# Will this change to a Trainium2 kernel pass its check?

The kernel runs 3 model parts in a row (ditxl, bertb, codegen350) on the 8 cores of one Trainium2 chip. It is written with Tile and Bass and kept as a source tree under src/, which a build step joins into one file. The check builds it, runs it in the instruction-level simulator with the race detector on, and compares the outputs with a reference. The source before the change passes.

## The change

~~~diff
--- a/src/ditxl/layer.py
+++ b/src/ditxl/layer.py
@@ -22,52 +22,51 @@
         p.table(ACT.Silu)
         p.stream.pump("d.in")
         s.cols = Columns(p, "d", loads.columns(p, s.ins), p.stream)
-        p.stream.pump("d.keys")
     def first_norm(self):
         p, s, b = self.p, self.s, self.b
         s.h = p.arena("d.h")
         qkv.prepare(p, s)
         mod.silu(p, s, b["mod"])
         p.table(ACT.Sqrt)
-        mod.send(p, "a", mod.multiply(p, s, "a", b["mod"]), "act")
+        partial = mod.multiply(p, s, "a", b["mod"])
+        one, two = norm_in.Group(p, s, 0, 1, FIRST_GROUP), norm_in.Group(p, s, 1, 2, SECOND_GROUP)
+        sums, squares = norm_in.passes(p, 1)
+        norm_in.stats(p, 0)
+        sums()
+        norm_in.apply(p, 0, "dve")
+        mod.send(p, "a", partial)
         p.stream.behind(p.arena("d.mine_a"))
         p.stream.pump("d.second")
-        mm.warm(p, WARM, 6)
-        one, three = norm_in.Group(p, s, 0, 1, FIRST_GROUP), norm_in.Group(p, s, 1, 2, SECOND_GROUP)
-        sums, squares = norm_in.passes(p, 1)
-        norm_in.stats(p, 0)
-        norm_in.stats(p, 2, [0])
-        sums()
-        norm_in.apply(p, 0, "dve")
         squares()
-        norm_in.stats(p, 2, [1, 2])
+        norm_in.stats(p, 2)
+        mm.warm(p, WARM, 3)
+        one.turn(0, range(K))
         s.cols.turn(b["mod"].bf())
         mod.bias(p, s)
-        one.turn(0, range(K))
-        mm.warm(p, WARM, 3)
+        mm.warm(p, WARM, 4)
+        for t in (2, 1):
+            norm_in.apply(p, t, "dve")
+            two.turn(t, range(8))
         mod.add(p, s, "a")
-        one.take(range(5))
+        one.take((0, 5, 1, 6, 2, 7, 3, 8, 4))
+        s.products = qkv.FirstHalf(p, s, b["first"])
+        s.products.add(slice(0, 128), (0, 5, 1, 6, 2, 7, 3, 8, 4))
         for t in (1, 2):
-            norm_in.apply(p, t, "dve")
-        one.take(range(5, K))
-        s.products = qkv.FirstHalf(p, s, b["first"])
-        s.products.add(slice(0, 128), range(5), 0, K - 1)
-        for t in (1, 2):
-            three.turn(t, range(8))
-        s.products.add(slice(0, 128), range(5, K), 0, K - 1)
-        for t in (1, 2):
-            three.turn(t, [8])
-        norm_in.stats(p, 3)
-        three.take((0, 4, 1, 5, 2, 6, 3, 7, 8))
+            two.turn(t, [8])
+        norm_in.stats(p, 3, [0, 1])
+        two.take((0, 4, 1, 5, 2, 6, 3, 7, 8))
     def qkv(self):
         p, s, b = self.p, self.s, self.b
-        s.products.add(slice(128, 384), (0, 4, 1, 5, 2, 6, 3, 7, 8), 0, 8)
+        s.products.add(slice(128, 384), (0, 4, 1, 5, 2, 6, 3, 7, 8))
+        sums, squares = norm_in.passes(p, 4)
+        norm_in.stats(p, 3, [2])
+        sums()
         norm_in.apply(p, 3, "pool")
-        norm_in.stats(p, 4)
-        norm_in.apply(p, 4, "act")
+        squares()
         norm_in.stats(p, 5)
         s.products.store()
-        norm_in.apply(p, 5, "dve")
+        for t in (4, 5):
+            norm_in.apply(p, t, "dve")
         norm_in.turn(p, s, 3, 3, b["turn"], ("dve", "act"))
         qkv.keys_and_queries(p, s, 0, 1, b["qkv"])
         mod.send(p, "b", mod.multiply(p, s, "b", b["mod_b"]))
--- a/src/ditxl/loads.py
+++ b/src/ditxl/loads.py
@@ -36,9 +36,8 @@
     down = DOWN_STEP * 128
     w_up = [whole(f"w_up{n}", tiled(i["w_up"][:, n * up : (n + 1) * up]), 3) for n in range(HTILES // UP_STEP)]
     w_down = [whole(f"w_down{n}", tiled(i["w_down"][:, n * down : (n + 1) * down]), 6) for n in range(K // DOWN_STEP)]
-    p.side.plan("d.in", [mod_a[0], lambda: mod.cond(p, i), x[0]])
-    p.stream.plan("d.in", mod_a[1:] + x[1:3])
-    p.stream.plan("d.keys", [w_k, w_q])
+    p.side.plan("d.in", [x[0], mod_a[0], lambda: mod.cond(p, i)])
+    p.stream.plan("d.in", mod_a[1:] + x[1:3] + [w_k, w_q])
     p.stream.plan("d.second", x[3:] + [w_v, b_v] + modulation("b", 2) + w_o + [x_own] + w_up[:3])
     p.stream.plan("d.qkv", [whole("b_o", i["b_o"][:].unsqueeze(0))] + w_up[3:] + modulation("c", 4))
     p.stream.plan("d.oproj", w_down)
--- a/src/ditxl/plan.py
+++ b/src/ditxl/plan.py
@@ -49,7 +49,7 @@
 SBUF |= {f"prob{h}": ((128, T // 128, T), BF, "d.attn", "d.attn") for h in range(MINE)}
 SBUF |= {f"xin{t}": ((128, D), BF, "d.in", "d.in" if t < 3 else "d.qkv") for t in range(T // 128)}
 SBUF |= {f"stats{t}": ((128, STATS), F32, "d.in", "d.in" if t < 3 else "d.qkv") for t in range(T // 128)}
-SBUF["junk"] = ((128, D), BF, "d.in", "d.in")
+SBUF["junk"] = ((128, D), BF, "d.in", "d.qkv")
 SBUF |= {n: ((128, K, WIDE), BF, "d.in", "d.attn") for n in ("w_q", "w_k", "w_v")}
 SBUF |= {f"w_o{i}": ((128, K, D // 3), BF, "d.in", "d.oproj") for i in range(3)}
 SBUF |= {f"w_up{i}": ((128, K, UP_STEP * 128), BF, "d.in" if i < 3 else "d.qkv", "d.up") for i in range(HTILES // UP_STEP)}
--- a/src/ditxl/qkv.py
+++ b/src/ditxl/qkv.py
@@ -36,11 +36,11 @@
     def __init__(self, p, s, banks):
         self.p, self.s = p, s
         self.acc = {(name, h): banks.f32() for h in range(MINE) for name in ("w_k", "w_q")}
-    def add(self, cut, ks, first, last):
+    def add(self, cut, ks):
         for k in ks:
             for (name, h), bank in self.acc.items():
                 w = self.p.arena("d." + name)[:, k, h * HD : (h + 1) * HD]
-                self.p.nc.tensor.matmul(bank[:HD, cut], lhsT=w, rhs=self.s.h[:, k, cut], start=k == first, stop=k == last, skip_group_check=True)
+                self.p.nc.tensor.matmul(bank[:HD, cut], lhsT=w, rhs=self.s.h[:, k, cut], start=k == ks[0], stop=k == ks[-1], skip_group_check=True)
     def store(self):
         for (name, h), bank in self.acc.items():
             (store_keys if name == "w_k" else store_queries)(self.p, self.s, bank, h, 0)
~~~

## Review

The diff extends the tile junk to d.qkv and changes the callers of norm_in.passes, stats and apply. Which lines of src/ place, write or read junk, and where are the passes, stats, apply and Group names defined?

~~~text
$ grep -rnE 'junk|def (passes|stats|apply|turn|take|prepare|warm|send|multiply|pump|plan|behind|table)\b|class (Group|Columns|Arena|Stream)' src
src/ditxl/norm_in.py:9:def stats(p, t, parts=range(PARTS)):
src/ditxl/norm_in.py:15:def passes(p, t):
src/ditxl/norm_in.py:17:    return norm.passes(p, scratch, x[:], p.arena("d.junk")[:], 128, D, p.eps6[:])
src/ditxl/norm_in.py:18:def apply(p, t, engine):
src/ditxl/norm_in.py:22:class Group:
src/ditxl/norm_in.py:32:    def turn(self, t, ks):
src/ditxl/norm_in.py:36:    def take(self, ks):
src/ditxl/norm_in.py:41:def turn(p, s, first, count, banks, engines):
src/ditxl/attn.py:113:def send(p):
src/ditxl/plan.py:52:SBUF["junk"] = ((128, D), BF, "d.in", "d.in")
src/ditxl/mod.py:23:def multiply(p, s, part, banks):
src/ditxl/mod.py:32:def send(p, part, sums, engine="dve"):
src/ditxl/loads.py:15:def plan(p, i):
src/ditxl/qkv.py:5:def prepare(p, s):
src/common/mm.py:6:def warm(p, bank, count):
src/common/prog.py:14:    def table(self, func):
src/common/turn.py:1:def turn(p, bank, src, rows, tiles):
src/common/norm.py:8:def passes(p, scratch, x, junk, rows, width, eps):
src/common/norm.py:11:        act(junk, x, ACT.Identity, accum_out=col(4))
src/common/norm.py:14:        act(junk, x, ACT.Square, bias=col(5), accum_out=col(6))
src/common/arena.py:13:class Arena:
src/common/arena.py:56:    def take(self):
src/common/stream.py:1:class Stream:
src/common/stream.py:6:    def plan(self, phase, loads):
src/common/stream.py:8:    def pump(self, phase):
src/common/stream.py:13:    def behind(self, source):
src/common/lanes.py:36:    def turn(self):
src/common/columns.py:1:class Columns:
src/common/columns.py:15:    def turn(self, bank):
src/common/gather.py:13:    def send(self, own, after):
src/bertb/attn.py:15:def turn(p, h, turns):
src/bertb/loads.py:12:def plan(p, i):
src/bertb/qkv.py:6:def prepare(p, s):
src/codegen350/attn.py:33:def turn(p, n, bank, last):
src/codegen350/loads.py:8:def plan(p, i):
~~~

The grep put junk at src/ditxl/plan.py line 52 and in norm_in.passes, and showed stats, passes, apply and Group in src/ditxl/norm_in.py. What do these functions read and write?

~~~text
$ cat -n src/ditxl/norm_in.py | sed -n '1,60p'
1	from src.common import norm
2	from src.common.evac import affine
3	from src.common.prog import BF
4	from src.ditxl import mod
5	from src.ditxl.config import D, K
6	PARTS = 3
7	def _tile(p, t):
8	    return p.arena(f"d.xin{t}"), p.arena(f"d.stats{t}")
9	def stats(p, t, parts=range(PARTS)):
10	    x, scratch = _tile(p, t)
11	    for i in parts:
12	        norm.part(p, scratch, x[:, i * D // PARTS : (i + 1) * D // PARTS], 128, i)
13	        if i == PARTS - 1:
14	            norm.root(p, scratch, 128, PARTS, p.eps6[:])
15	def passes(p, t):
16	    x, scratch = _tile(p, t)
17	    return norm.passes(p, scratch, x[:], p.arena("d.junk")[:], 128, D, p.eps6[:])
18	def apply(p, t, engine):
19	    x, scratch = _tile(p, t)
20	    rstd, shift = norm.finish(p, scratch, 128)
21	    affine(p, x[:], x[:], rstd, shift, engine=engine)
22	class Group:
23	    def __init__(self, p, s, first, count, places):
24	        self.p, self.s, self.first, self.width = p, s, first, count * 128
25	        self.places = {k: (n, i, engine) for n, (bank, ks, engine) in enumerate(places) for i, k in enumerate(ks)}
26	        self.banks, self.tiles = [bank for bank, _, _ in places], {}
27	    def _at(self, k):
28	        n, i, engine = self.places[k]
29	        if n not in self.tiles:
30	            self.tiles[n] = self.p.arena.bank(self.banks[n], (128, 1024), BF)
31	        return self.tiles[n][:, i * self.width : (i + 1) * self.width], engine
32	    def turn(self, t, ks):
33	        at = (t - self.first) * 128
34	        for k in ks:
35	            self.p.nc.tensor.transpose(self._at(k)[0][:, at : at + 128], self.p.arena(f"d.xin{t}")[:, k * 128 : (k + 1) * 128], self.p.ident[:])
36	    def take(self, ks):
37	        at, s = self.first * 128, self.s
38	        for k in ks:
39	            view, engine = self._at(k)
40	            affine(self.p, s.h[:, k, at : at + self.width], view, mod.column(s, 1, k), mod.column(s, 0, k), engine=engine)
41	def turn(p, s, first, count, banks, engines):
42	    for k in range(K):
43	        group = Group(p, s, first, count, [(banks.take(), [k], engines[k % len(engines)])])
44	        for t in range(first, first + count):
45	            group.turn(t, [k])
46	        group.take([k])
~~~

The grep named src/ditxl/plan.py line 52 as the place where junk is listed with a first and a last phase. Which other tiles does the plan list, with what sizes and phases, and which limits or fixed positions does it set?

~~~text
$ cat -n src/ditxl/plan.py | sed -n '1,80p'
1	from src.common.norm import STATS
2	from src.common.prog import BF, F32
3	from src.ditxl.config import D, DOWN_STEP, HD, HTILES, K, MINE, OWN, T, UP_STEP, WIDE
4	SBUF = {
5	    "col_rows": ((128, 128), BF, "d.in", "d.in"),
6	    "cols": ((128, 128), F32, "d.in", "d.out"),
7	    "x_own": ((OWN, D), BF, "d.in", "d.oproj"),
8	    "cond": ((2, 128), BF, "d.in", "d.in"),
9	    "silu": ((128, 2), BF, "d.in", "d.attn"),
10	    "mine_a": ((128, 2 * K), F32, "d.in", "d.in"),
11	    "mod_every_a": ((128, 9, 2 * K), F32, "d.in", "c.out"),
12	    "mod_a": ((128, 2 * K), F32, "d.in", "d.qkv"),
13	    "h": ((128, K, T), BF, "d.in", "d.attn"),
14	    "q": ((128, MINE, T), BF, "d.in", "d.attn"),
15	    "k": ((128, MINE, T), BF, "d.in", "d.attn"),
16	    "v": ((128, T // 128, MINE, HD + 1), BF, "d.in", "d.attn"),
17	    "top": ((128, MINE, T // 128), F32, "d.attn", "d.attn"),
18	    "neg": ((128, MINE, T // 128), BF, "d.attn", "d.attn"),
19	    "rec": ((128, MINE, T // 128, 1), F32, "d.attn", "d.attn"),
20	    "mix": ((128, T // 128, WIDE), BF, "d.attn", "d.attn"),
21	    "mix_own": ((OWN, 8, WIDE), BF, "d.in", "c.out"),
22	    "b_o": ((1, D), BF, "d.qkv", "d.oproj"),
23	    "gate_halves": ((128, 2, K), BF, "d.attn", "d.attn"),
24	    "b_v": ((1, WIDE), BF, "d.in", "d.attn"),
25	    "gate": ((OWN, D), F32, "d.attn", "d.oproj"),
26	    "mixt": ((128, K, OWN), BF, "d.oproj", "d.oproj"),
27	    "x1": ((OWN, D), F32, "d.oproj", "d.down"),
28	    "stats": ((128, STATS), F32, "d.oproj", "d.oproj"),
29	    "normed": ((OWN, D), BF, "d.oproj", "d.oproj"),
30	    "h2": ((128, K, OWN), BF, "d.oproj", "d.up"),
31	    "h2_mate": ((128, K, OWN), BF, "d.in", "c.out"),
32	    "hid": ((128, HTILES, 2 * OWN), BF, "d.up", "d.down"),
33	    "part": ((128, K, OWN), BF, "d.down", "d.out"),
34	    "got": ((128, K, OWN), BF, "d.in", "c.out"),
35	    "gated": ((128, K), F32, "d.up", "d.out"),
36	    "x1t": ((128, K, OWN), F32, "d.up", "d.out"),
37	    "y": ((128, K, OWN), BF, "d.out", "b.oproj"),
38	    "y_next": ((128, 6, OWN // 2), BF, "d.down", "b.oproj"),
39	    "y_rows": ((OWN, D), BF, "d.out", "b.qkv"),
40	}
41	for part in "bc":
42	    SBUF |= {
43	        f"mine_{part}": ((128, 2 * K), F32, "d.in", "d.attn"),
44	        f"mod_every_{part}": ((128, 9, 2 * K), F32, "d.in", "c.out"),
45	        f"mod_{part}": ((128, 2 * K), F32, "d.in", "d.out"),
46	    }
47	for part, first, last in (("a", "d.in", "d.in"), ("b", "d.in", "d.qkv"), ("c", "d.qkv", "d.attn")):
48	    SBUF |= {f"w_mod_{part}{n}": ((128, D), BF, first, last) for n in range(2)} | {f"w_mod_{part}2": ((16, 2 * D), BF, first, last)}
49	SBUF |= {f"prob{h}": ((128, T // 128, T), BF, "d.attn", "d.attn") for h in range(MINE)}
50	SBUF |= {f"xin{t}": ((128, D), BF, "d.in", "d.in" if t < 3 else "d.qkv") for t in range(T // 128)}
51	SBUF |= {f"stats{t}": ((128, STATS), F32, "d.in", "d.in" if t < 3 else "d.qkv") for t in range(T // 128)}
52	SBUF["junk"] = ((128, D), BF, "d.in", "d.in")
53	SBUF |= {n: ((128, K, WIDE), BF, "d.in", "d.attn") for n in ("w_q", "w_k", "w_v")}
54	SBUF |= {f"w_o{i}": ((128, K, D // 3), BF, "d.in", "d.oproj") for i in range(3)}
55	SBUF |= {f"w_up{i}": ((128, K, UP_STEP * 128), BF, "d.in" if i < 3 else "d.qkv", "d.up") for i in range(HTILES // UP_STEP)}
56	SBUF |= {f"w_down{i}": ((128, HTILES, DOWN_STEP * 128), BF, "d.oproj", "d.down") for i in range(K // DOWN_STEP)}
57	BANKS = {
58	    "mod": (7, 6), "first": (4, 5, 6, 7), "turn": (2, 3, 0, 1), "qkv": (4, 5), "mod_b": (7,),
59	    "scores": (0, 2, 4), "mix": (6, 7),
60	    "gate": (0, 1, 2), "oproj": (3, 4, 5), "oturn": (6, 7), "ffn": (0, 1, 2, 3), "out": (4, 5),
61	}
62	WARM, WARM_NORM = 3, 0
63	FIRST_GROUP = ((0, range(0, 5), "act"), (1, range(5, 9), "dve"))
64	SECOND_GROUP = ((2, range(0, 4), "act"), (3, range(4, 8), "dve"), (0, range(8, 9), "act"))
~~~

The grep named class Arena at src/common/arena.py line 13, and the diff reads tiles by p.arena. How does the arena turn a tile's first and last phase into an address, and what does it do when tiles do not fit?

~~~text
$ cat -n src/common/arena.py | sed -n '1,75p'
1	from concourse import mybir
2	from src.common.prog import BF, F32, PSUM
3	LIMIT = 212_000
4	BANK = 2048
5	class Slot:
6	    def __init__(self, shape, dtype, first, last):
7	        self.shape, self.dtype, self.first, self.last = list(shape), dtype, first, last
8	        size = mybir.dt.size(dtype)
9	        for n in shape[1:]:
10	            size *= n
11	        self.size = -(-size // 32) * 32
12	        self.at = None
13	class Arena:
14	    def __init__(self, p, phases, plans):
15	        self.p, self.phases, self.now = p, {n: i for i, n in enumerate(phases)}, 0
16	        self.slots, self.made = {}, {}
17	        for layer, plan in plans.items():
18	            for name, (shape, dtype, first, last) in plan.items():
19	                self.slots[f"{layer}.{name}"] = Slot(shape, dtype, self.phases[first], self.phases[last])
20	        self.gap = self.place()
21	    def place(self):
22	        for gap in range(len(self.phases), 0, -1):
23	            if self.fits(gap):
24	                return gap
25	        raise AssertionError(f"the plan needs more than {LIMIT} bytes of a partition")
26	    def fits(self, enough):
27	        done = []
28	        for slot in sorted(self.slots.values(), key=lambda s: (-s.size, s.first)):
29	            best = None
30	            for at in sorted({0} | {o.at + o.size for o in done}):
31	                shared = [o for o in done if o.at < at + slot.size and at < o.at + o.size]
32	                gap = min([max(slot.first, o.first) - min(slot.last, o.last) for o in shared], default=enough)
33	                if at + slot.size <= LIMIT and gap > 0 and (best is None or min(gap, enough) > best[0]):
34	                    best = (min(gap, enough), at)
35	            if best is None:
36	                return False
37	            slot.at = best[1]
38	            done.append(slot)
39	        return True
40	    def open(self, sbuf, psum):
41	        self.sbuf, self.psum = sbuf, psum
42	    def enter(self, phase):
43	        assert self.phases[phase] >= self.now, phase
44	        self.now = self.phases[phase]
45	    def __call__(self, name):
46	        slot = self.slots[name]
47	        assert slot.first <= self.now <= slot.last, f"{name} is used outside its phases"
48	        if name not in self.made:
49	            self.made[name] = self.sbuf.tile(slot.shape, slot.dtype, name=name.replace(".", "_"), offset=slot.at)
50	        return self.made[name]
51	    def bank(self, i, shape=(128, 512), dtype=F32):
52	        return self.psum.tile(list(shape), dtype, name=f"bank{i}", offset=i * BANK)
53	class Banks:
54	    def __init__(self, p, banks):
55	        self.p, self.banks, self.n = p, tuple(banks), 0
56	    def take(self):
57	        self.n += 1
58	        return self.banks[(self.n - 1) % len(self.banks)]
59	    def f32(self):
60	        return self.p.arena.bank(self.take())
61	    def bf(self):
62	        return self.p.arena.bank(self.take(), (128, 1024), BF)
63	    def pair(self):
64	        return self.p.arena.bank(self.take(), (128, 2, 512))
~~~

The three reads showed bank lists and phases in src/ditxl/plan.py and a greedy placement by size and phase in src/common/arena.py. Open hazards: placement of longer-lived junk, banks 0 to 3 and 4 to 7, statistics order, and queue order. norm_in calls src/common/norm.py: which columns do part, root, passes and finish use, on which engines?

~~~text
$ cat -n src/common/norm.py | sed -n '1,60p'
1	from src.common.prog import ACT, ALU
2	STATS = 64
3	def part(p, scratch, x, rows, i):
4	    p.nc.vector.bn_stats(scratch[:rows, 8 + 6 * i : 14 + 6 * i], x)
5	def root(p, scratch, rows, parts, eps):
6	    p.nc.vector.bn_aggr(scratch[:rows, 0:2], scratch[:rows, 8 : 8 + 6 * parts])
7	    p.nc.scalar.activation(scratch[:rows, 2:3], scratch[:rows, 1:2], ACT.Sqrt, bias=eps[:rows])
8	def passes(p, scratch, x, junk, rows, width, eps):
9	    act, col = p.nc.scalar.activation, lambda i: scratch[:rows, i : i + 1]
10	    def first():
11	        act(junk, x, ACT.Identity, accum_out=col(4))
12	        act(col(5), col(4), ACT.Identity, scale=-1.0 / width)
13	    def second():
14	        act(junk, x, ACT.Square, bias=col(5), accum_out=col(6))
15	        act(col(0), col(4), ACT.Identity, scale=1.0 / width)
16	        act(col(2), col(6), ACT.Sqrt, bias=eps[:rows], scale=1.0 / width)
17	    return first, second
18	def finish(p, scratch, rows):
19	    mean, _, rstd, shift = (scratch[:rows, i : i + 1] for i in range(4))
20	    p.nc.vector.reciprocal(rstd, rstd)
21	    p.nc.vector.scalar_tensor_tensor(shift, mean, -1.0, rstd, ALU.mult, ALU.mult)
22	    return rstd, shift
~~~

The grep named multiply at line 23 and send at line 32 of src/ditxl/mod.py, and the diff moves send and changes its engine from act to dve. Which banks, tiles and queues do silu, multiply, send, add and bias use?

~~~text
$ cat -n src/ditxl/mod.py | sed -n '1,70p'
1	from src.common.evac import affine
2	from src.common.prog import ACT, ALU, AXES, CORES
3	from src.ditxl.config import D, K
4	ROWS = D // CORES
5	HEIGHTS = (128, ROWS - 128)
6	PARTS = {"a": (0, 2), "b": (2, 2), "c": (4, 2)}
7	GAINS = (1, 4)
8	def column(s, i, k):
9	    part = "abc"[i // 2]
10	    at = (i - PARTS[part][0]) * K + k
11	    return s.mod[part][:, at : at + 1]
12	def cond(p, i):
13	    tile = p.arena("d.cond")
14	    p.nc.vector.memset(tile[:], 0.0)
15	    return tile, [(tile[k : k + 1, :rows], i["cond"][:, k * 128 : k * 128 + rows]) for k, rows in enumerate(HEIGHTS)]
16	def silu(p, s, banks):
17	    nc = p.nc
18	    turned = banks.bf()
19	    nc.tensor.transpose(turned[:, :2], p.arena("d.cond")[:], p.ident[:2, :2])
20	    s.silu = p.arena("d.silu")
21	    nc.scalar.activation(s.silu[:], turned[:, :2], ACT.Silu)
22	    s.mod = {}
23	def multiply(p, s, part, banks):
24	    nc, tiles = p.nc, PARTS[part][1] * K
25	    acc = banks.f32()
26	    high, low = [p.arena(f"d.w_mod_{part}{n}") for n in range(2)], p.arena(f"d.w_mod_{part}2")
27	    for k, rows in enumerate(HEIGHTS):
28	        for j in range(tiles):
29	            w = low[:, j * 128 : (j + 1) * 128] if k else high[j // K][:, j % K * 128 : (j % K + 1) * 128]
30	            nc.tensor.matmul(acc[:, j : j + 1], lhsT=w, rhs=s.silu[:rows, k : k + 1], start=k == j == 0, stop=k == 1, skip_group_check=True)
31	    return acc[:, :tiles]
32	def send(p, part, sums, engine="dve"):
33	    own, every = p.arena("d.mine_" + part), p.arena("d.mod_every_" + part)
34	    affine(p, own[:], sums, engine=engine)
35	    p.exchange.broadcast(every[:, :CORES, :], own[:], repeat="R p c -> S p R c")
36	def bias(p, s):
37	    at = s.cols.at["b_mod"]
38	    for part, (first, count) in PARTS.items():
39	        for i in range(first, first + count):
40	            src, n = s.cols.cols[:, at + i * K : at + (i + 1) * K], (i - first) * K
41	            affine(p, p.arena("d.mod_every_" + part)[:, CORES, n : n + K], src, bias=1.0 if i in GAINS else None, engine="dve")
42	def add(p, s, part):
43	    s.mod[part] = p.arena("d.mod_" + part)[:]
44	    p.nc.vector.tensor_reduce(s.mod[part], p.arena("d.mod_every_" + part)[:].rearrange("p r c -> p c r"), AXES.X, ALU.add)
~~~

The diff changes the layer functions in src/ditxl/layer.py around lines 22 to 74. Which phases are entered around first_norm and qkv, and which loads, sends and tiles come before and after the changed lines?

~~~text
$ cat -n src/ditxl/layer.py | sed -n '1,80p'
1	from types import SimpleNamespace
2	from src.common import mm
3	from src.common.arena import Banks
4	from src.common.columns import Columns
5	from src.common.ffn import MATE, OWN, PairFFN
6	from src.common.gather import Rows
7	from src.common.prog import ACT
8	from src.ditxl import attn, loads, mod, norm_in, oproj, qkv, residual
9	from src.ditxl.config import FFN, K, LONG, SPANS
10	from src.ditxl.config import OWN as ROWS
11	from src.ditxl.plan import BANKS, FIRST_GROUP, SECOND_GROUP, WARM, WARM_NORM
12	class Layer:
13	    def __init__(self, p):
14	        self.p = p
15	        self.s = SimpleNamespace(ins={k.removeprefix(LONG): v for k, v in p.ins.items() if k.startswith(LONG)})
16	        self.b = {name: Banks(p, banks) for name, banks in BANKS.items()}
17	        self.s.out = Rows(p, "y0_rows", p.outs[0], ROWS, SPANS)
18	        loads.plan(p, self.s.ins)
19	    def first_loads(self):
20	        p, s = self.p, self.s
21	        p.side.pump("d.in")
22	        p.table(ACT.Silu)
23	        p.stream.pump("d.in")
24	        s.cols = Columns(p, "d", loads.columns(p, s.ins), p.stream)
25	        p.stream.pump("d.keys")
26	    def first_norm(self):
27	        p, s, b = self.p, self.s, self.b
28	        s.h = p.arena("d.h")
29	        qkv.prepare(p, s)
30	        mod.silu(p, s, b["mod"])
31	        p.table(ACT.Sqrt)
32	        mod.send(p, "a", mod.multiply(p, s, "a", b["mod"]), "act")
33	        p.stream.behind(p.arena("d.mine_a"))
34	        p.stream.pump("d.second")
35	        mm.warm(p, WARM, 6)
36	        one, three = norm_in.Group(p, s, 0, 1, FIRST_GROUP), norm_in.Group(p, s, 1, 2, SECOND_GROUP)
37	        sums, squares = norm_in.passes(p, 1)
38	        norm_in.stats(p, 0)
39	        norm_in.stats(p, 2, [0])
40	        sums()
41	        norm_in.apply(p, 0, "dve")
42	        squares()
43	        norm_in.stats(p, 2, [1, 2])
44	        s.cols.turn(b["mod"].bf())
45	        mod.bias(p, s)
46	        one.turn(0, range(K))
47	        mm.warm(p, WARM, 3)
48	        mod.add(p, s, "a")
49	        one.take(range(5))
50	        for t in (1, 2):
51	            norm_in.apply(p, t, "dve")
52	        one.take(range(5, K))
53	        s.products = qkv.FirstHalf(p, s, b["first"])
54	        s.products.add(slice(0, 128), range(5), 0, K - 1)
55	        for t in (1, 2):
56	            three.turn(t, range(8))
57	        s.products.add(slice(0, 128), range(5, K), 0, K - 1)
58	        for t in (1, 2):
59	            three.turn(t, [8])
60	        norm_in.stats(p, 3)
61	        three.take((0, 4, 1, 5, 2, 6, 3, 7, 8))
62	    def qkv(self):
63	        p, s, b = self.p, self.s, self.b
64	        s.products.add(slice(128, 384), (0, 4, 1, 5, 2, 6, 3, 7, 8), 0, 8)
65	        norm_in.apply(p, 3, "pool")
66	        norm_in.stats(p, 4)
67	        norm_in.apply(p, 4, "act")
68	        norm_in.stats(p, 5)
69	        s.products.store()
70	        norm_in.apply(p, 5, "dve")
71	        norm_in.turn(p, s, 3, 3, b["turn"], ("dve", "act"))
72	        qkv.keys_and_queries(p, s, 0, 1, b["qkv"])
73	        mod.send(p, "b", mod.multiply(p, s, "b", b["mod_b"]))
74	    def attention(self):
75	        p, s, b = self.p, self.s, self.b
76	        attn.Attention(p, s, BANKS["scores"], BANKS["mix"]).run()
77	        attn.send(p)
78	        sums = mod.multiply(p, s, "c", b["mod_b"])
79	        mod.add(p, s, "b")
80	        oproj.gate_rows(p, s, b["gate"])
~~~

The reads showed statistics columns 0 to 6 and 8 up in src/common/norm.py, the send through p.exchange in src/ditxl/mod.py, and no phase entries in src/ditxl/layer.py. The diff's junk tile depends on phases through Arena.enter. Where in src/ are phases entered, first_norm and qkv called, and stream created?

~~~text
$ grep -rnE '\.enter\(|Arena\(|first_norm|first_loads|\.qkv\(|Stream\(|exchange =|Exchange\(|"d\.(in|qkv)"|\.behind\(' src
src/ditxl/layer.py:19:    def first_loads(self):
src/ditxl/layer.py:21:        p.side.pump("d.in")
src/ditxl/layer.py:23:        p.stream.pump("d.in")
src/ditxl/layer.py:26:    def first_norm(self):
src/ditxl/layer.py:33:        p.stream.behind(p.arena("d.mine_a"))
src/ditxl/plan.py:5:    "col_rows": ((128, 128), BF, "d.in", "d.in"),
src/ditxl/plan.py:6:    "cols": ((128, 128), F32, "d.in", "d.out"),
src/ditxl/plan.py:7:    "x_own": ((OWN, D), BF, "d.in", "d.oproj"),
src/ditxl/plan.py:8:    "cond": ((2, 128), BF, "d.in", "d.in"),
src/ditxl/plan.py:9:    "silu": ((128, 2), BF, "d.in", "d.attn"),
src/ditxl/plan.py:10:    "mine_a": ((128, 2 * K), F32, "d.in", "d.in"),
src/ditxl/plan.py:11:    "mod_every_a": ((128, 9, 2 * K), F32, "d.in", "c.out"),
src/ditxl/plan.py:12:    "mod_a": ((128, 2 * K), F32, "d.in", "d.qkv"),
src/ditxl/plan.py:13:    "h": ((128, K, T), BF, "d.in", "d.attn"),
src/ditxl/plan.py:14:    "q": ((128, MINE, T), BF, "d.in", "d.attn"),
src/ditxl/plan.py:15:    "k": ((128, MINE, T), BF, "d.in", "d.attn"),
src/ditxl/plan.py:16:    "v": ((128, T // 128, MINE, HD + 1), BF, "d.in", "d.attn"),
src/ditxl/plan.py:21:    "mix_own": ((OWN, 8, WIDE), BF, "d.in", "c.out"),
src/ditxl/plan.py:22:    "b_o": ((1, D), BF, "d.qkv", "d.oproj"),
src/ditxl/plan.py:24:    "b_v": ((1, WIDE), BF, "d.in", "d.attn"),
src/ditxl/plan.py:31:    "h2_mate": ((128, K, OWN), BF, "d.in", "c.out"),
src/ditxl/plan.py:34:    "got": ((128, K, OWN), BF, "d.in", "c.out"),
src/ditxl/plan.py:43:        f"mine_{part}": ((128, 2 * K), F32, "d.in", "d.attn"),
src/ditxl/plan.py:44:        f"mod_every_{part}": ((128, 9, 2 * K), F32, "d.in", "c.out"),
src/ditxl/plan.py:45:        f"mod_{part}": ((128, 2 * K), F32, "d.in", "d.out"),
src/ditxl/plan.py:47:for part, first, last in (("a", "d.in", "d.in"), ("b", "d.in", "d.qkv"), ("c", "d.qkv", "d.attn")):
src/ditxl/plan.py:50:SBUF |= {f"xin{t}": ((128, D), BF, "d.in", "d.in" if t < 3 else "d.qkv") for t in range(T // 128)}
src/ditxl/plan.py:51:SBUF |= {f"stats{t}": ((128, STATS), F32, "d.in", "d.in" if t < 3 else "d.qkv") for t in range(T // 128)}
src/ditxl/plan.py:52:SBUF["junk"] = ((128, D), BF, "d.in", "d.in")
src/ditxl/plan.py:53:SBUF |= {n: ((128, K, WIDE), BF, "d.in", "d.attn") for n in ("w_q", "w_k", "w_v")}
src/ditxl/plan.py:54:SBUF |= {f"w_o{i}": ((128, K, D // 3), BF, "d.in", "d.oproj") for i in range(3)}
src/ditxl/plan.py:55:SBUF |= {f"w_up{i}": ((128, K, UP_STEP * 128), BF, "d.in" if i < 3 else "d.qkv", "d.up") for i in range(HTILES // UP_STEP)}
src/ditxl/loads.py:39:    p.side.plan("d.in", [mod_a[0], lambda: mod.cond(p, i), x[0]])
src/ditxl/loads.py:40:    p.stream.plan("d.in", mod_a[1:] + x[1:3])
src/ditxl/loads.py:43:    p.stream.plan("d.qkv", [whole("b_o", i["b_o"][:].unsqueeze(0))] + w_up[3:] + modulation("c", 4))
src/schedule.py:18:PHASES = ("d.in", "d.qkv", "d.attn", "d.oproj", "d.up", "d.down", "d.out",
src/schedule.py:30:        "d.in": [d.first_norm], "d.qkv": [d.qkv, b.columns, c.columns], "d.attn": [d.attention], "d.oproj": [d.project],
src/schedule.py:34:        "c.in": [c.first_norm, keys(64, 96), b.rows, c.residual],
src/schedule.py:39:    p.arena = Arena(p, PHASES, {"const": consts.PLAN, "d": ditxl_plan.SBUF, "b": bertb_plan.SBUF, "c": codegen350_plan.SBUF})
src/schedule.py:42:        p.stream = Stream(p, p.nc.sync, 6, "load")
(56 lines in all)
~~~

The grep in the first look put class Stream at line 1 of src/common/stream.py, with plan, pump and behind, whose lists the diff reorders. In which order and on which queue do planned loads go out, what does behind make the queue wait on, and how is the callable entry for mod.cond handled?

~~~text
$ cat -n src/common/stream.py | sed -n '1,60p'
1	class Stream:
2	    def __init__(self, p, queue, ring, name):
3	        self.p, self.queue, self.turn = p, queue, 0
4	        self.sems = [p.tc.alloc_semaphore(f"{name}{i}") for i in range(ring)]
5	        self.lists = {}
6	    def plan(self, phase, loads):
7	        self.lists.setdefault(phase, []).extend(loads)
8	    def pump(self, phase):
9	        for load in self.lists.pop(phase, ()):
10	            self.issue(*load())
11	    def after(self, tile):
12	        self.queue.keepalive_nop([self.queue.lower_ap(tile[:])])
13	    def behind(self, source):
14	        self.queue.clobber_nop([self.queue.lower_ap(source[:])])
15	    def issue(self, tile, pieces):
16	        queue, ring, done = self.queue, len(self.sems), {}
17	        with self.p.tc.tile_critical(name="load", done=done):
18	            for dst, src in pieces:
19	                sem = self.sems[self.turn % ring]
20	                self.turn += 1
21	                value = max((v for s, v in done if s is sem), default=0) + 16
22	                if value > 16:
23	                    queue.wait_ge(sem, value - 16)
24	                done.pop((sem, value - 16), None)
25	                done[sem, value] = [tile]
26	                queue.dma_start(out=dst, in_=src).then_inc(sem, 16)
27	def repeated(vec, rows):
28	    return vec[:].unsqueeze(0).to_broadcast([rows, vec.shape[0]])
29	def cut(dst, src, axis, parts):
30	    n = dst.shape[axis]
31	    assert n % parts == 0 and dst.shape == src.shape
32	    at = [tuple(slice(None) if a != axis else slice(i * n // parts, (i + 1) * n // parts) for a in range(len(dst.shape))) for i in range(parts)]
33	    return [(dst[i], src[i]) for i in at]
~~~

The lines showed phases starting at src/schedule.py line 18, first_norm alone in d.in and d.qkv followed by two columns functions at line 30, and a ring stream of 6 at line 42. How are phases entered there, what is emitted between them, and which engine carries side?

~~~text
$ cat -n src/schedule.py | sed -n '14,75p'
14	from src.common.stream import Stream
15	from src.ditxl import config as ditxl_config
16	from src.ditxl import layer as ditxl
17	from src.ditxl import plan as ditxl_plan
18	PHASES = ("d.in", "d.qkv", "d.attn", "d.oproj", "d.up", "d.down", "d.out",
19	          "b.qkv", "b.attn", "b.oproj", "b.up", "b.down", "b.out",
20	          "c.in", "c.qkv", "c.attn", "c.out")
21	def shard_spec(every):
22	    return ditxl_config.shards(every) | bertb_config.shards(every) | codegen350_config.shards(every)
23	WRITTEN = ("d.mod_every_a", "d.mod_every_b", "d.mod_every_c", "d.mix_own", "d.h2_mate", "d.got",
24	           "b.x", "b.mix_own", "b.h_mate", "b.got", "c.h_every", "c.parts")
25	EXCHANGES = len(WRITTEN) + 5
26	HOLDS = ("d.oproj", "d.up", "b.qkv", "b.oproj", "b.up", "b.out", "c.qkv")
27	def stages(d, b, c):
28	    keys = lambda first, last: lambda: c.turn_keys(first, last)
29	    return {
30	        "d.in": [d.first_norm], "d.qkv": [d.qkv, b.columns, c.columns], "d.attn": [d.attention], "d.oproj": [d.project],
31	        "d.up": [d.up, b.turn_columns, c.turn_columns], "d.down": [lambda: d.down(b.hand_over)], "d.out": [d.rows, keys(0, 16)],
32	        "b.qkv": [b.qkv, lambda: d.send_rows(d.p.arena("b.x"))], "b.attn": [b.attention, keys(16, 48)], "b.oproj": [lambda: d.store(1, 2), b.project, keys(48, 64)],
33	        "b.up": [lambda: d.store(0), b.up, c.turn_weights], "b.down": [b.down, c.clear], "b.out": [b.second_norm],
34	        "c.in": [c.first_norm, keys(64, 96), b.rows, c.residual],
35	        "c.qkv": [c.qkv, lambda: b.send_rows(b.p.arena("c.h_every"))], "c.attn": [c.attention, b.store], "c.out": [c.finish],
36	    }
37	def run(tc, ins, outs):
38	    p = Prog(tc, ins, outs)
39	    p.arena = Arena(p, PHASES, {"const": consts.PLAN, "d": ditxl_plan.SBUF, "b": bertb_plan.SBUF, "c": codegen350_plan.SBUF})
40	    with tc.sbuf_pool(name="arena", bufs=1) as sbuf, tc.tile_pool(name="banks", bufs=1, space=PSUM) as psum, ExitStack() as stack:
41	        p.arena.open(sbuf, psum)
42	        p.stream = Stream(p, p.nc.sync, 6, "load")
43	        p.side = Stream(p, p.nc.scalar, 10, "side")
44	        p.lanes = Lanes(p, "lane", act=p.nc.scalar, dve=p.nc.vector)
45	        p.made = tc.alloc_semaphore("made")
46	        d, b, c = ditxl.Layer(p), bertb.Layer(p), codegen350.Layer(p)
47	        p.arena.enter(PHASES[0])
48	        written = [p.arena(n)[:] for n in WRITTEN] + [d.s.out.slots, b.s.out.slots, c.open_rows()]
49	        p.exchange = Exchange(p, stack, written, EXCHANGES)
50	        stack.enter_context(by_hand(p))
51	        d.first_loads()
52	        consts.make(p)
53	        order = stages(d, b, c)
54	        for phase in PHASES:
55	            p.arena.enter(phase)
56	            if phase in HOLDS:
57	                p.stream.after(p.sent)
58	            p.stream.pump(phase)
59	            for stage in order[phase]:
60	                stage()
~~~

Lines 54 to 60 showed that each phase is entered and its loads pumped before its stages, so the d.qkv loads precede the new junk writes. The longer junk presses on placement, and FirstHalf.add lost two arguments. Which sizes and long-lived tiles fill the early phases, and who calls products.add?

~~~text
$ grep -rnE '"d\.(in|qkv)", "[bc]\.|^[A-Z_, ]*(UP_STEP|DOWN_STEP|HTILES|MINE|WIDE|OWN|HD|HEADS|FFN)[A-Z_, ]* = |^T[, ].* = |^D[, ].* = |^K[, ].* = |products\.|FirstHalf|import .*by_hand|def by_hand' src
src/ditxl/config.py:2:T, D, HEADS, HD, FF = 768, 1152, 16, 72, 4608
src/ditxl/config.py:4:OWN = 96
src/ditxl/config.py:5:MINE = 2
src/ditxl/config.py:6:WIDE = MINE * HD
src/ditxl/config.py:8:HTILES = HID // 128
src/ditxl/config.py:9:UP_STEP, DOWN_STEP = 3, 3
src/ditxl/config.py:13:FFN = SimpleNamespace(OWN=OWN, K=K, HTILES=HTILES, UP_STEP=UP_STEP, DOWN_STEP=DOWN_STEP)
src/ditxl/layer.py:53:        s.products = qkv.FirstHalf(p, s, b["first"])
src/ditxl/layer.py:54:        s.products.add(slice(0, 128), range(5), 0, K - 1)
src/ditxl/layer.py:57:        s.products.add(slice(0, 128), range(5, K), 0, K - 1)
src/ditxl/layer.py:64:        s.products.add(slice(128, 384), (0, 4, 1, 5, 2, 6, 3, 7, 8), 0, 8)
src/ditxl/layer.py:69:        s.products.store()
src/ditxl/plan.py:11:    "mod_every_a": ((128, 9, 2 * K), F32, "d.in", "c.out"),
src/ditxl/plan.py:21:    "mix_own": ((OWN, 8, WIDE), BF, "d.in", "c.out"),
src/ditxl/plan.py:31:    "h2_mate": ((128, K, OWN), BF, "d.in", "c.out"),
src/ditxl/plan.py:34:    "got": ((128, K, OWN), BF, "d.in", "c.out"),
src/ditxl/plan.py:44:        f"mod_every_{part}": ((128, 9, 2 * K), F32, "d.in", "c.out"),
src/ditxl/qkv.py:35:class FirstHalf:
src/schedule.py:12:from src.common.order import by_hand
src/common/order.py:4:def by_hand(p):
src/common/consts.py:3:FIRST, LAST = "d.in", "c.out"
src/common/ffn.py:3:OWN, MATE = 0, 1
src/bertb/config.py:2:T, D, HEADS, HD, FF = 384, 768, 12, 64, 3072
src/bertb/config.py:4:OWN = 48
src/bertb/config.py:5:MINE = 2
src/bertb/config.py:6:WIDE = MINE * HD
src/bertb/config.py:8:HTILES = HID // 128
src/bertb/config.py:9:UP_STEP, DOWN_STEP = 3, 3
src/bertb/config.py:14:FFN = SimpleNamespace(OWN=OWN, K=K, HTILES=HTILES, UP_STEP=UP_STEP, DOWN_STEP=DOWN_STEP)
src/bertb/plan.py:11:    "x": ((128, 8, K, OWN), BF, "d.in", "c.out"),
src/bertb/plan.py:19:    "mix_own": ((OWN, 8, WIDE), BF, "d.in", "c.out"),
src/bertb/plan.py:27:    "h_mate": ((128, K, OWN), BF, "d.in", "c.out"),
src/bertb/plan.py:31:    "got": ((128, K, OWN), BF, "d.in", "c.out"),
src/codegen350/config.py:1:B, D, HEADS, HD, FF, PAST = 96, 1024, 16, 64, 4096, 128
src/codegen350/config.py:3:OWN = B // 8
src/codegen350/config.py:4:MINE = 2
src/codegen350/config.py:5:WIDE = MINE * HD
src/codegen350/config.py:7:HTILES = HID // 128
src/codegen350/plan.py:21:    "h_every": ((128, 8, K, OWN), BF, "d.in", "c.out"),
src/codegen350/plan.py:32:    "parts": ((B, D), BF, "d.in", "c.out"),
(41 lines in all)
~~~

The grep showed products.add called at layer.py lines 54, 57 and 64, all replaced by the diff, and sizes D=1152, T=768; HTILES' value and other plans' unmatched tiles were not shown. It also gave by_hand in src/common/order.py, entered at schedule.py line 50. Does it keep program order across engines?

~~~text
$ cat -n src/common/order.py | sed -n '1,60p'
1	from concourse import mybir
2	ENGINES = mybir.EngineType
3	ALL = (ENGINES.PE, ENGINES.Activation, ENGINES.DVE, ENGINES.Pool, ENGINES.SP)
4	def by_hand(p):
5	    return p.tc.manual_schedule(engines=set(ALL))
6	def weave(*lanes):
7	    lanes = [list(lane) for lane in lanes]
8	    longest = max(len(lane) for lane in lanes)
9	    marks = [((i + 0.5) * longest / len(lane), n, step) for n, lane in enumerate(lanes) for i, step in enumerate(lane)]
10	    for _, _, step in sorted(marks, key=lambda m: m[:2]):
11	        step()
~~~

Lines 4 and 5 of src/common/order.py put PE, Activation, DVE, Pool and SP under a manual schedule; they do not show how Tile orders tile releases. That point, the total placement under LIMIT and the load semaphores between separate loads stay open, each weighed as likely harmless. Does the check on the changed kernel confirm a pass?

## Verdict

1. The change delays the part-a send, moves its copy to DVE, interleaves banks 0 to 3, gives tile 4 activation statistics and keeps junk through d.qkv.
2. Junk: arena.py line 47 asserts phases; the new last phase admits passes(4). Line 33 forbids overlap between phase-sharing slots. Fit under LIMIT 212000 was not summed, so it is open, but one tile of 1152 * 2 = 2304 bytes likely fits.
3. Statistics: norm.py uses columns 0, 2, 4, 5, 6 in passes and 0, 2 and 3 in finish. Tile 3's part 2 still precedes its root and apply; sums and squares of tile 4 precede apply.
4. Banks: norm_in.py lines 27 to 31 make tiles lazily, so the second group's bank 0 appears after one.take. The bank 3 warm precedes its transposes. Bank list mod keeps the order 7, 6, 7, before FirstHalf takes 4 to 7.
5. Accumulation: both new sequences cover nine k values, with start on the first and stop on the last.
6. Queues: behind(mine_a) follows send. Schedule.py line 58 pumps d.qkv before its stage; those slots cannot share junk. Moving w_k and w_q ahead of the column loads changes ring turns; semaphore reuse between loads is open, likely kept by tile_critical.
7. The heaviest risk is placement; it likely holds, so the kernel likely passes.

Forecast: passes.

## The check

~~~text
tile_stack_ditxl_bertb_codegen350.py: 45 modules, 1742 lines
Relative error of output 0 in the simulator: 2.319e-03
Relative error of output 1 in the simulator: 4.205e-03
Relative error of output 2 in the simulator: 5.598e-03
1 passed
~~~

## What the pass rests on

The check answered that the changed kernel passes, with relative errors 2.319e-03, 4.205e-03 and 5.598e-03; it does not show why. The placement and the load semaphores between loads were not settled by lines. Line 17 of norm_in.py fetches junk for tile 4 in phase d.qkv. Does the build stop at the arena's phase assertion when junk again ends at d.in?

The last phase d.qkv of junk in src/ditxl/plan.py reserves its bytes while the activation passes of tile 4 write there; arena.py line 33 keeps slots that share a phase apart. With d.in as last phase, a slot that starts in d.qkv may lie on those bytes, and norm_in.passes(p, 4) asks for junk after schedule.py line 55 has entered d.qkv. The assertion at arena.py line 47 should then refuse the kernel at the build, before any simulated run.

~~~diff
--- a/src/ditxl/plan.py
+++ b/src/ditxl/plan.py
@@ -49,7 +49,7 @@
 SBUF |= {f"prob{h}": ((128, T // 128, T), BF, "d.attn", "d.attn") for h in range(MINE)}
 SBUF |= {f"xin{t}": ((128, D), BF, "d.in", "d.in" if t < 3 else "d.qkv") for t in range(T // 128)}
 SBUF |= {f"stats{t}": ((128, STATS), F32, "d.in", "d.in" if t < 3 else "d.qkv") for t in range(T // 128)}
-SBUF["junk"] = ((128, D), BF, "d.in", "d.qkv")
+SBUF["junk"] = ((128, D), BF, "d.in", "d.in")
 SBUF |= {n: ((128, K, WIDE), BF, "d.in", "d.attn") for n in ("w_q", "w_k", "w_v")}
 SBUF |= {f"w_o{i}": ((128, K, D // 3), BF, "d.in", "d.oproj") for i in range(3)}
 SBUF |= {f"w_up{i}": ((128, K, UP_STEP * 128), BF, "d.in" if i < 3 else "d.qkv", "d.up") for i in range(HTILES // UP_STEP)}
~~~

It should be refused at the build: likely an AssertionError from src/common/arena.py line 47 with the text "d.junk is used outside its phases", raised from norm_in.passes called in Layer.qkv, with no simulator output.

~~~text
tile_stack_ditxl_bertb_codegen350.py: 45 modules, 1742 lines
src/main.py:6: in tile_stack_ditxl_bertb_codegen350_kernel
src/schedule.py:60: in schedule__run
src/ditxl/layer.py:61: in qkv
src/ditxl/norm_in.py:17: in ditxl_norm_in__passes
src/common/arena.py:47: in __call__
E   AssertionError: d.junk is used outside its phases
1 failed
~~~

## Why

The change calls norm_in.passes(p, 4) in Layer.qkv, and that function asks the arena for d.junk after src/schedule.py line 55 has entered d.qkv. The new last phase of junk in src/ditxl/plan.py admits this request at src/common/arena.py line 47. With d.in restored as the last phase, the build stopped at line 47 with "d.junk is used outside its phases"; with d.qkv the kernel passed. That run isolates the phase limit alone: it stopped before any simulation, so it does not show whether another slot would have shared the bytes, nor does it test the new bank, accumulation, send or load orders. In these runs, the kernel passed where junk was requested within its planned phases and was refused where it was requested after its last one.

Read before the verdict: src/ditxl/norm_in.py:1-60, src/ditxl/plan.py:1-80, src/common/arena.py:1-75, src/common/norm.py:1-60, src/ditxl/mod.py:1-70, src/ditxl/layer.py:1-80, src/common/stream.py:1-60, src/schedule.py:14-75, src/common/order.py:1-60.
